# Will this change to a Trainium2 kernel pass its check?

The kernel runs 4 model parts in a row (aimv2, gmlpb, mamba370, rnnt) on the 8 cores of one Trainium2 chip. It is written with Tile and Bass and kept as a source tree under src/, which a build step joins into one file. The check builds it, runs it in the instruction-level simulator with the race detector on, and compares the outputs with a reference. The source before the change passes.

## The change

~~~diff
--- a/src/aimv2/dense.py
+++ b/src/aimv2/dense.py
@@ -8,7 +8,7 @@
 from src.gmlpb.loads import constants
 from src.gmlpb.position import Turn, pad
 from src.mamba370 import weights
-ISSUE = {1: "down01", 2: "win1", 4: "win2", 5: "win0"}
+ISSUE = {1: "down01", 2: "wout0"}
 def dense(k):
     nc = k.nc
     with section(k, "aimv2_dense"):
@@ -20,7 +20,7 @@
         own.last_root()
         c = own.sums(1)
         k.pe.hold(nc.sync, c)
-        k.stream.issue("wpg")
+        k.stream.issue("win2")
         ready = [own.last_turn(k.bank[6])]
         own.root()
         turn.tiles(k.bank[4:6], 0)
@@ -29,7 +29,6 @@
         gate_up.ahead(k, 0, (k.bank[0], k.bank[1]))
         ready += own.turn((k.bank[7], k.bank[6]))
         gate_up.ahead(k, 1, (k.bank[2], k.bank[3]))
-        k.stream.take(nc.vector)
         nc.scalar.preload_act_table_set(SILU)
         for _ in range(2):
             copied = turn.copy(nc.scalar, k.act)
@@ -41,8 +40,6 @@
                 k.stream.issue(ISSUE[g])
             if g == 1:
                 weights.halves(k)
-            if 2 <= g <= 4:
-                weights.fold(k, g - 2)
         ready = gate_up.gate_up(k, ready, behind)
         nc.scalar.preload_act_table_set(LN_EXP)
         k.act(nc.scalar.activation(k["hf"][:], k["hdt"][:, 1, :], ACT.Exp))
@@ -52,6 +49,7 @@
         counts = [first_sums(k, 0, bank, cols=cols, late=(gate_up.GROUPS[-1][0], ready[-1])) for bank, cols in pieces]
         sums = gate_up.later(k, 0, (k.bank[1], k.bank[2]))
         ready = dense_in.norm_in(k, [(lambda i=i, p=p: first_out(k, 0, *p, counts[i]), p[1]) for i, p in enumerate(pieces)], k.bank[4])
+        k.stream.issue("wpg")
         nc.scalar.preload_act_table_set(GELU)
         left = gate_up.later_out(k, 0, (k.bank[1], k.bank[2]), sums)
         k.io[0].hold(nc.tensor, rows)
--- a/src/common/outputs.py
+++ b/src/common/outputs.py
@@ -27,12 +27,10 @@
         return gather(k, ("y1_all", 768, 512, _tokens(k["y1"], ABC)))
 def store_early(k, y1):
     mark = k.nc.dram_tensor("mark", [1, 16], BF16)
-    behind = k.nc.sync.dma_start(out=mark[:, :], in_=k["recv5_1"][0:1, 0, 0, 0:16])
-    with k.tc.issue_after(behind.ins):
+    with k.tc.issue_after(k.nc.sync.dma_start(out=mark[:, :], in_=k["recv5_1"][0:1, 0, 0, 0:16]).ins):
         store(k, k.outs[1], y1[:])
-    return behind
-def late(k, behind):
-    with k.tc.issue_after(behind.ins):
+def late(k, after):
+    with k.tc.issue_after(after.ins):
         y0, = gather(k, ("y0_all", 768, 1024, _tokens(k["y0_0"], ABC)))
     store(k, k.outs[0][0:768, :], y0[:])
     y2, = gather(k, ("y2_all", 512, 1024, _tokens(k["y2"], AB)))
--- a/src/common/vectors.py
+++ b/src/common/vectors.py
@@ -11,6 +11,7 @@
     "ucols": (CONST + 1152, [128, 14], F32),
     "bsrep": (CONST + 768, [97, 192], BF16),
     "skip": (CONST + 4288, [128, 2], BF16),
+    "skipf": (CONST + 1216, [128, 2], F32),
     "hdt": (CONST + 4320, [128, 2, 4], BF16),
     "hf": (CONST + 4352, [128, 4], F32),
     "h0": (CONST + 1664, [SEQ, 512], BF16),
--- a/src/gmlpb/dense_out.py
+++ b/src/gmlpb/dense_out.py
@@ -3,6 +3,7 @@
 from src.common.pe import Feed, warm
 from src.common.section import behind, finished, section
 from src.mamba370.own import norm_in, turned
+from src.mamba370.weights import fold
 def dense_out(k):
     nc, pe, dve = k.nc, k.pe, k.dve
     with section(k, "gmlpb_out"):
@@ -21,7 +22,7 @@
                     dve.hold(nc.tensor, dve(nc.vector.tensor_tensor(prod[half, tiles], k["recv3_1"][half].rearrange("p (j i) t -> p i j t", i=2)[:, i], u[half, tiles], ALU.mult)))
             if g == 0:
                 dve.hold(nc.sync)
-                k.stream.issue("rback0")
+                k.stream.issue("down10")
             for t in range(4 * g, 4 * g + 4):
                 mm = nc.tensor.matmul(k.bank[5][0:ABC, :], prod[:, t, :], k[f"wout{t // 6}"][:, t % 6, :], start=False, stop=t == 11)
         c = pe(mm)
@@ -39,6 +40,7 @@
         first = first_sums(k, 1, k.bank[7], 0, 8)
         rest.drain()
         summed = pe.n
+        fold(k, 2)
         pe.hold(nc.vector, first)
         first_part(k, k.bank[7])
         release(k, 0)
--- a/src/gmlpb/spatial.py
+++ b/src/gmlpb/spatial.py
@@ -2,7 +2,7 @@
 from src.common.dims import ALU
 from src.common.section import behind, finished, section
 from src.gmlpb.config import parts
-from src.mamba370.weights import tap_diagonals
+from src.mamba370.weights import fold, tap_diagonals
 def spatial(k):
     nc, pe = k.nc, k.pe
     with section(k, "gmlpb_spatial"):
@@ -17,6 +17,7 @@
                     if not started:
                         started = True
                         pe.hold(nc.sync, pe(mm))
+                        k.stream.take(nc.vector)
                         k.stream.issue("wout1")
                 pe.hold(nc.vector, pe(mm))
                 out, off = (t.rearrange("p (c t) -> p c t", c=4) for t in (ps[:, 0:384], k["goff"][:, q, 384 * th:384 * th + 384]))
@@ -26,8 +27,10 @@
         for b in range(4):
             finished(k, f"bank{b}", (pe, pe.n), copied[b])
         behind(k)
-        k.dve.hold(nc.vector)
+        k.dve.hold(nc.scalar)
         tap_diagonals(k)
+        for part in range(2):
+            fold(k, part)
         sums = gate_up.later(k, 2, (k.bank[5], k.bank[6]))
         gate_up.later_out(k, 2, (k.bank[5], k.bank[6]), sums)
 
--- a/src/mamba370/sequence.py
+++ b/src/mamba370/sequence.py
@@ -1,6 +1,5 @@
-from src.aimv2.down import first_out, first_pieces
 from src.common.lanes import Steps
-from src.common.pe import Feed, warm
+from src.common.pe import warm
 from src.common.section import behind, finished, section
 from src.mamba370 import link, steps
 from src.mamba370.mix import Mix
@@ -73,27 +72,21 @@
         link.values(k, s, bank[7])
         mix.near(2)
         mix.product(0)
-        s.need(nc.tensor, "behind")
-        tail = Feed(first_pieces(k, 1, bank[0], 8))
-        tail.take(2)
         mix.cut(3)
         mix.join(1)
         mix.far(2)
         mix.product(1)
-        tail.take(2)
         p.silu("z1")
         p.tanh("z0")
         mix.near(3)
         mix.join(2)
         mix.far(3)
         mix.product(2)
-        tail.take(3)
         p.silu("z0")
         mix.finish(0)
         part.square(0)
         for t in range(4):
             part.product(t, 0)
-        tail.take(3)
         mix.join(3)
         mix.product(3)
         mix.finish(1)
@@ -116,8 +109,6 @@
             finished(k, f"send5_{i}", *[s.at[f"O{t}"] for t in tiles], *([s.at["Q"]] if i == 1 else []))
         k.stream.release("mwo", *s.at["Y7"])
         behind(k)
-        tail.drain()
-        first_out(k, 1, bank[0])
         s.need(nc.tensor, "O3")
         warm(k, k.bank[7], 1)
 
--- a/src/mamba370/weights.py
+++ b/src/mamba370/weights.py
@@ -1,9 +1,10 @@
-from src.common.dims import ALU
+from src.common.dims import ACT, ALU
 from src.common.vectors import column
 def halves(k):
     taps = column(k, "taps", 16)
     k.dve.hold(k.nc.vector)
     k.dve(k.nc.vector.tensor_scalar(taps, taps, 0.5, None, ALU.mult))
+    k.dve(k.nc.vector.tensor_copy(k["skipf"][:], k["skip"][:]))
     k.dve(k.nc.vector.tensor_scalar(k["ghalf"][:], column(k, "mamba370_g_a", 8)[:, 4:8], 0.5, None, ALU.mult))
 def fold(k, part):
     nc, dve, wf, cols = k.nc, k.dve, k["wf"], column(k, "mamba370_g_a", 8)
@@ -18,10 +19,10 @@
         last = nc.vector.scalar_tensor_tensor(wf[:, kt, lo:lo + n], src[:, kt + 4, 0:n], g[:, kt:kt + 1], wf[:, kt, lo:lo + n], ALU.mult, ALU.add)
     k.stream.release(name, dve, dve(last), last=part > 0)
 def tap_diagonals(k):
-    nc = k.nc
+    act, ident = k.nc.scalar.activation, k["ident"][:]
     for j in range(16):
-        last = nc.vector.tensor_scalar(k["dtap"][:, j, :], k["ident"][:], column(k, "taps", 16)[:, j:j + 1], None, ALU.mult)
+        last = act(k["dtap"][:, j, :], ident, ACT.Copy, scale=column(k, "taps", 16)[:, j:j + 1])
     for f in range(2):
-        last = nc.vector.tensor_scalar(k["dskip"][:, f, :], k["ident"][:], k["skip"][:, f:f + 1], None, ALU.mult)
-    k.dve(last)
+        last = act(k["dskip"][:, f, :], ident, ACT.Copy, scale=k["skipf"][:, f:f + 1])
+    k.act(last)
 
--- a/src/rnnt/last.py
+++ b/src/rnnt/last.py
@@ -1,4 +1,4 @@
-from src.aimv2.down import release, rest_out, rest_sums
+from src.aimv2.down import first_out, first_pieces, release, rest_out, rest_sums
 from src.common.dims import LN_EXP, SIGMOID
 from src.common.pe import Feed, warm
 from src.common.section import behind, finished, section
@@ -21,7 +21,8 @@
         ready = own.add(k, scale, k.bank[2], summed, "y2T0")
         driven = drive.drive(k, ready)
         k.pool.hold(nc.vector, padded)
-        at, rest = {}, Feed(rest_sums(k, k.bank[0], 8, 22))
+        at, left = {}, Feed(first_pieces(k, 1, k.bank[0], 8))
+        rest = Feed(rest_sums(k, k.bank[3], 8, 22))
         def between(i):
             if i in LOADS:
                 k.pe.hold(nc.sync)
@@ -30,22 +31,28 @@
                 at["rows"] = own.rows(k, at.get("second", ready), k.bank[2], f"y2T{i // 4}")
             if i in (1, 2):
                 at["sums"] = own.add_up(k, i + 1, k.bank[3])
-            if i:
+            left.take(4)
+            if i == 3:
+                at["left"] = k.pe.n
+            if i == 3:
+                k.dve.hold(nc.tensor, at["second"])
+            if i > 2:
                 rest.take(1)
-            if i == 7:
-                at["rest"] = k.pe.n
-                release(k, 1, 2)
             if i == 8:
                 mlp.early(k, k.dve.n)
             if i == 9:
-                warm(k, k.bank[3], 2)
+                at["rest"] = k.pe.n
+                release(k, 1, 2)
+                warm(k, k.bank[2], 2)
         def after(i):
             if i in (0, 4):
                 own.rows_out(k, at["rows"], k.bank[2], i // 4)
-            if i == 7:
-                rest_out(k, k.bank[0], at["rest"], "y0_1")
             if i == 2:
                 at["second"] = own.add(k, scale, k.bank[3], at["sums"], "y2T1")
+            if i == 3:
+                first_out(k, 1, k.bank[0], count=at["left"])
+            if i == 9:
+                rest_out(k, k.bank[3], at["rest"], "y0_1")
         end = loop.loop(k, driven, first_n, between, after)
         nc.scalar.preload_act_table_set(LN_EXP)
         end = mlp.mlp(k, end)
--- a/src/rnnt/mlp.py
+++ b/src/rnnt/mlp.py
@@ -19,7 +19,7 @@
     nc, pe, act, dve = k.nc, k.pe, k.act, k.dve
     x, wide = _input(k), lambda t: t.unsqueeze(1).to_broadcast([128, 4, 64])
     bo = column(k, "rnnt_b_o", 4).unsqueeze(2).to_broadcast([128, 4, 64])
-    warm(k, k.bank[3], 1)
+    warm(k, k.bank[2], 1)
     pe.hold(nc.vector, c)
     c = dve(nc.vector.tensor_tensor(k["rxb"][:], x, bo, ALU.add))
     dve(nc.vector.tensor_tensor(k["x3"][:], x, bo, ALU.add))
@@ -27,7 +27,7 @@
     for j in range(4):
         last = nc.tensor.matmul(k.bank[1][:, 0:64], k["ones"][:], k["rxb"][:, j, :], start=j == 0, stop=j == 3)
     c = pe(last)
-    warm(k, k.bank[3], 3)
+    warm(k, k.bank[2], 3)
     pe.hold(nc.vector, c)
     dve.hold(nc.vector)
     c = dve(nc.vector.scalar_tensor_tensor(k["xc"][:], wide(k.bank[1][:, 0:64]), -1 / DIM, k["x3"][:], ALU.mult, ALU.add))
@@ -46,7 +46,7 @@
     for part in ("rxb", "xlo"):
         for j in range(4):
             _rows(k, j // 2, slice(128 * (j % 2), 128 * (j % 2) + 128), k[part][:, j, :], k["ident"][:], part == "rxb" and j % 2 == 0)
-    warm(k, k.bank[3], 2)
+    warm(k, k.bank[2], 2)
     dve.hold(nc.vector, gained)
     g, b = k["xg"], column(k, "rnnt_b_m", 4)
     dve(nc.vector.tensor_tensor(g[:], g[:], wide(k["xrs"][:]), ALU.mult))
--- a/src/schedule.py
+++ b/src/schedule.py
@@ -10,19 +10,19 @@
 from src.mamba370.sequence import sequence
 from src.rnnt.last import last
 from src.rnnt import loads as rnnt_loads
-LOADS = [*gmlpb_loads.POSITION, *aimv2_loads.FIRST[:11], mamba_loads.W_IN[0], *aimv2_loads.FIRST[11:], *mamba_loads.W_IN[1:],
-         *aimv2_loads.DOWN[0], *gmlpb_loads.W_IN, *gmlpb_loads.W_OUT, aimv2_loads.DOWN[1][0], *mamba_loads.W_OUT, rnnt_loads.GATES[2],
-         *aimv2_loads.DOWN[1][1:], rnnt_loads.GATES[3], *rnnt_loads.GATES[:2], *rnnt_loads.DENSE]
-SLOT = [*range(13),
-        0, 13, 1,
-        2, 3,
-        4, 5, 6,
-        7, 0, 2,
-        14, 8,
-        9, 13, 2,
-        10, 11, 12,
-        7, 14,
-        1, 8, 0, 3, 4]
+LOADS = [*gmlpb_loads.POSITION, *aimv2_loads.FIRST, *gmlpb_loads.W_IN[:2], *aimv2_loads.DOWN[0], gmlpb_loads.W_IN[2], gmlpb_loads.W_OUT[0],
+         *mamba_loads.W_IN, gmlpb_loads.W_OUT[1], aimv2_loads.DOWN[1][0], *mamba_loads.W_OUT, *rnnt_loads.GATES[2:], *rnnt_loads.GATES[:2],
+         *aimv2_loads.DOWN[1][1:], *rnnt_loads.DENSE]
+SLOT = [*range(14), 1,
+        0, 2,
+        4, 5, 6, 7,
+        14,
+        8, 9, 3,
+        10, 11,
+        0,
+        2, 7, 8, 14,
+        12, 13,
+        1, 9, 10, 4, 11]
 def run(k):
     attention(k)
     turn = "R e S t -> S e R t"
@@ -36,9 +36,12 @@
     arrived = k.nc.gpsimd.tensor_copy(k["ghalf"][0:1, 0:1], k["recv4"][0:1, 0, 0, 0:1])
     early = outputs.gather_early(k, arrived)
     sequence(k)
-    for h in range(2):
-        exchange.send(k, *[(k[f"recv5_{i}"][:], k[f"send5_{i}"][:], "R p S q l -> S p R q l") for i in range(2 * h, 2 * h + 2)])
-    behind = outputs.store_early(k, *early)
+    part = lambda i: (k[f"recv5_{i}"][:], k[f"send5_{i}"][:], "R p S q l -> S p R q l")
+    exchange.send(k, part(0), part(1))
+    arrived = k.nc.gpsimd.tensor_copy(k["ghalf"][0:1, 1:2], k["recv5_1"][0:1, 0, 0, 0:1])
+    with k.tc.issue_after(arrived.ins):
+        exchange.send(k, part(2), part(3))
+    outputs.store_early(k, *early)
     last(k)
-    outputs.late(k, behind)
+    outputs.late(k, arrived)
 
~~~

## Review

The diff moves loads between slots in src/schedule.py, and adds skipf at CONST + 1216 in src/common/vectors.py. What else lies in the constants region in the bytes from CONST + 1216 on, and until when is it live?

~~~text
$ cat -n src/common/vectors.py | sed -n '1,70p'
1	import concourse.bass as bass
2	from src.common.arena import CONST
3	from src.common.dims import BF16, F32, SEQ
4	from src.common.pe import flip, flip_out
5	FIRST = {"gmlpb_g_a0": 0, "gmlpb_b_a0": 4, "mamba370_g_a": 8, "mamba370_g_o": 16, "taps": 18, "rnnt_g_m": 34, "rnnt_b_m": 38, "rnnt_b_mup": 42, "rnnt_b_in": 58, "rnnt_b_o": 70}
6	ROWS = 74
7	PLAN = {
8	    "rows": (CONST + 3488, [ROWS, 128], BF16),
9	    "cols": (CONST + 1280, [128, ROWS], F32),
10	    "urows": (CONST + 4032, [14, 128], BF16),
11	    "ucols": (CONST + 1152, [128, 14], F32),
12	    "bsrep": (CONST + 768, [97, 192], BF16),
13	    "skip": (CONST + 4288, [128, 2], BF16),
14	    "hdt": (CONST + 4320, [128, 2, 4], BF16),
15	    "hf": (CONST + 4352, [128, 4], F32),
16	    "h0": (CONST + 1664, [SEQ, 512], BF16),
17	    "ghalf": (CONST + 4640, [128, 4], F32),
18	}
19	def column(k, name, n):
20	    return k["cols"][:, FIRST[name]:FIRST[name] + n]
21	def load(k, lane, pid):
22	    nc, ins, rows = k.nc, k.ins, k["rows"]
23	    start = nc.gpsimd.dma_start
24	    for name, lo in FIRST.items():
25	        if name != "taps":
26	            src = ins[name].rearrange("(k p) -> k p", p=128)
27	            lane.dma(start(out=rows[lo:lo + src.shape[0], :], in_=src))
28	    taps, lo = ins["mamba370_taps"], FIRST["taps"]
29	    for f in range(2):
30	        lane.dma(start(out=rows[lo + 4 * f:lo + 4 * f + 4, :], in_=taps[:, bass.ds(pid * 256 + 128 * f, 128)]))
31	        lane.dma(start(out=rows[lo + 8 + 4 * f:lo + 12 + 4 * f, :], in_=taps[:, 2048 + 128 * f:2176 + 128 * f]))
32	    b_in = ins["gmlpb_b_in0"][0:1536]
33	    lane.dma(start(out=k["urows"][0:8, :], in_=b_in.rearrange("(c f) -> c f", f=192)[:, 0:128]))
34	    lane.dma(start(out=k["urows"][8:12, :].rearrange("j (h f) -> j h f", h=2), in_=b_in.rearrange("(j h f) -> j h f", h=2, f=192)[:, :, 128:192]))
35	    g, b = (ins[f"gmlpb_{n}_s0"][bass.ds(pid * 192, 192)] for n in "gb")
36	    lane.dma(start(out=k["urows"][12:13, :], in_=g[0:128].unsqueeze(0)))
37	    for i in range(2):
38	        lane.dma(start(out=k["urows"][13:14, 64 * i:64 * i + 64], in_=g[128:192].unsqueeze(0)))
39	    lane.dma(start(out=k["bsrep"][0:96, :], in_=b.partition_broadcast(96)))
40	    lane.dma(start(out=k["prow"][96:97, :], in_=ins["gmlpb_b_pos0"].rearrange("t o -> o t")))
41	    for h in range(4):
42	        out = k["skip"][64 * (h % 2):64 * (h % 2) + 64, h // 2:h // 2 + 1]
43	        lane.dma(start(out=out, in_=ins["mamba370_skip"][h:h + 1].partition_broadcast(64), allow_slow_non_contiguous=True))
44	    for i, n in enumerate(("dt_bias", "a_log")):
45	        lane.dma(start(out=k["hdt"][:, i, :], in_=ins[f"mamba370_{n}"].partition_broadcast(128)))
46	    lane.dma(start(out=k["h0"][:], in_=ins["rnnt_h0"]))
47	    return lane.n
48	def turn(k, banks):
49	    view, c = flip(k, banks[0], k["rows"], ROWS, 1)
50	    flip_out(k, k["cols"][:].unsqueeze(1), view, c)
51	    view, c = flip(k, banks[1], k["urows"], 14, 1)
52	    flip_out(k, k["ucols"][:].unsqueeze(1), view, c)
~~~

Lines 9 to 12 of src/common/vectors.py show ucols ending at CONST + 1152 + 56 = CONST + 1208, and cols starting at CONST + 1280, so within PLAN nothing meets skipf at 1216 to 1224; bsrep ends at 768 + 384 = 1152. Which other files place tiles by CONST, and where are the stream's slots, takes, issues, releases and its class?

~~~text
$ grep -rnE 'CONST \+|CONST =|CONST,|stream\.(issue|take|release)|stream =|class |SLOT|dict\(|first_pieces|k\["skip' src
src/main.py:27:    k.stream = Stream(k, schedule.LOADS, schedule.SLOT)
src/aimv2/down.py:5:def first_pieces(k, n, bank, lo=0, hi=TILES, cols=slice(0, 512), late=(TILES, 0)):
src/aimv2/down.py:16:    Feed(first_pieces(k, *args, **kwargs)).drain()
src/aimv2/down.py:40:            k.stream.release(f"down{n}{j}", k.pe, k.pe.n)
src/aimv2/norm.py:7:class Norm:
src/aimv2/project.py:5:class Own:
src/aimv2/project.py:27:                k.stream.release(f"wo{j}", k.pe, c)
src/aimv2/plan.py:2:from src.common.arena import CONST, EXTRA, RECV
src/aimv2/plan.py:26:    "mx": (CONST + 5216, [128, 10, 4], F32),
src/aimv2/plan.py:27:    "nm": (CONST + 5376, [128, 10], F32),
src/aimv2/plan.py:28:    "rinv": (CONST + 5440, [128, 12], F32),
src/aimv2/dense.py:17:        k.stream.issue("gu5")
src/aimv2/dense.py:23:        k.stream.issue("wpg")
src/aimv2/dense.py:32:        k.stream.take(nc.vector)
src/aimv2/dense.py:41:                k.stream.issue(ISSUE[g])
src/aimv2/attention.py:36:        ga, w, own_lane, vector_lane = k.io[TILES], dict(zip("kqv", k.io[TILES + 1:TILES + 4])), k.io[TILES + 4], k.io[TILES + 5]
src/aimv2/attention.py:43:        k.stream.issue("gate4")
src/aimv2/scores.py:4:class Scores:
src/aimv2/attend.py:7:class Attend:
src/aimv2/qkv.py:5:class Heads:
src/aimv2/gate_up.py:28:                k.stream.release(f"{m}{f // 4}", k.pe, k.pe.n)
src/aimv2/gate_up.py:30:                k.stream.release("gu5", k.pe, k.pe.n)
src/schedule.py:16:SLOT = [*range(13),
src/common/kit.py:4:class Banks:
src/common/kit.py:13:class Kit:
src/common/arena.py:5:CONST = 0
src/common/arena.py:9:SLOT = 8 * KB
src/common/arena.py:10:SLOTS = 14
src/common/arena.py:11:EXTRA = RING + SLOT * SLOTS
src/common/arena.py:12:class Arena:
src/common/stream.py:1:from src.common.arena import RING, SLOT, SLOTS
src/common/stream.py:4:class Stream:
src/common/stream.py:7:        self.lane = [Lane(k.tc, f"slot{s}") for s in range(SLOTS + 1)]
src/common/stream.py:24:        return self.k.place(name, RING + SLOT * s, shape)
src/common/lanes.py:1:class Lane:
src/common/lanes.py:17:class Ring:
src/common/lanes.py:30:class Steps:
src/common/consts.py:4:    "ident": (CONST, [128, 128], BF16),
src/common/consts.py:5:    "ones": (CONST + 256, [128, 128], BF16),
src/common/consts.py:6:    "causal": (CONST + 512, [128, 128], BF16),
(88 lines in all)
~~~

The grep listed src/common/stream.py with 14 slots plus one lane more, and no other CONST tile it printed reaches 1208 to 1224 (causal ends at 768, mx starts at 5216), which closes skipf's placement for the printed lines. How does Stream place slot 14, and what do issue, take and release order?

~~~text
$ cat -n src/common/stream.py | sed -n '1,75p'
1	from src.common.arena import RING, SLOT, SLOTS
2	from src.common.lanes import Lane
3	from src.common.section import finished
4	class Stream:
5	    def __init__(self, k, loads, slots):
6	        self.k, self.loads, self.next = k, loads, 0
7	        self.lane = [Lane(k.tc, f"slot{s}") for s in range(SLOTS + 1)]
8	        self.slot = {load[0]: s for load, s in zip(loads, slots, strict=True)}
9	        self.holder, self.freed = {}, set()
10	        self.credit, self.arrival = {}, {}
11	        k.lanes += self.lane
12	        k.loose |= set(self.lane)
13	    def restart(self):
14	        self.credit, self.arrival = {}, {}
15	    def take(self, engine):
16	        name, shape, _ = self.loads[self.next]
17	        s = self.slot[name]
18	        old = self.holder.get(s)
19	        assert old is None or old in self.freed, f"{name} would overwrite {old}, which is still in use"
20	        for lane, count in self.credit.pop(s, ()):
21	            lane.hold(engine, count)
22	        self.holder[s] = name
23	        self.next += 1
24	        return self.k.place(name, RING + SLOT * s, shape)
25	    def issue(self, upto):
26	        k = self.k
27	        while upto not in self.holder.values() or self.holder[self.slot[upto]] != upto:
28	            name, _, parts = self.loads[self.next]
29	            t, lane = self.take(k.nc.sync), self.lane[self.slot[name]]
30	            for where, src in parts(k):
31	                lane.dma(k.nc.sync.dma_start(out=t[where], in_=src))
32	            self.arrival[name] = lane.n
33	            finished(k, name, (lane, lane.n))
34	    def ready(self, engine, *names):
35	        for name in names:
36	            if name in self.arrival:
37	                self.lane[self.slot[name]].hold(engine, self.arrival[name])
38	    def release(self, name, lane, count, last=True):
39	        s = self.slot[name]
40	        arrived = [(self.lane[s], self.arrival[name])] if name in self.arrival else []
41	        finished(self.k, name, *arrived, (lane, count))
42	        if last:
43	            self.credit[s] = ((lane, count),)
44	            self.freed.add(name)
~~~

Stream.take (lines 15 to 24 of src/common/stream.py) places a tile without a DMA and makes the given engine wait for the slot's credit; it asserts the old holder freed. Which names and order do the load lists in the diff's src/schedule.py expand to, which releases and tile uses name them?

~~~text
$ grep -rnE '^(FIRST|DOWN|W_IN|W_OUT|GATES|DENSE|POSITION) = |^ +\(?f?"(w|gu|gate|down|u|wo|win|wout|m|r)[a-z0-9{}]*", \[|\("(win|wout|wf|wpg|rback|r|m)[a-z0-9]*", \[|lambda k: ' src
src/aimv2/loads.py:5:    return lambda k: [(ALL, k.ins[name][k0:k1, lo:lo + n].rearrange("(k p) n -> p k n", p=128))]
src/aimv2/loads.py:7:    return lambda k: [((ALL, i), k.ins[f"aimv2_w_{m}"][:, lo:lo + n].rearrange("(k p) n -> p k n", p=128)) for i, m in enumerate(("gate", "up"))]
src/aimv2/loads.py:9:    return lambda k: [((ALL, slice(0, cnt)), k.ins["aimv2_w_down"][1024 * j:1024 * j + 128 * cnt, 512 * n:512 * n + 512].rearrange("(k p) n -> p k n", p=128))]
src/aimv2/loads.py:10:FIRST = [(f"wo{j}", [128, 4, 1024], _cols("aimv2_w_o", 0, 1024, 512 * j, 512 * j + 512)) for j in range(2)]
src/aimv2/loads.py:14:DOWN = [[(f"down{n}{j}", [128, 8, 512], _down(n, j, cnt)) for j, cnt in enumerate((8, 8, 6))] for n in range(2)]
src/common/outputs.py:29:    mark = k.nc.dram_tensor("mark", [1, 16], BF16)
src/common/vectors.py:5:FIRST = {"gmlpb_g_a0": 0, "gmlpb_b_a0": 4, "mamba370_g_a": 8, "mamba370_g_o": 16, "taps": 18, "rnnt_g_m": 34, "rnnt_b_m": 38, "rnnt_b_mup": 42, "rnnt_b_in": 58, "rnnt_b_o": 70}
src/gmlpb/loads.py:5:    return lambda k: [(ALL, k.ins["gmlpb_w_in0"][:, 1024 * j:1024 * j + 1024].rearrange("(k p) n -> p k n", p=128))]
src/gmlpb/loads.py:23:POSITION = [(f"wp{h}", [ABC, 4, T], _w_pos(h)) for h in range(2)]
src/gmlpb/loads.py:24:W_IN = [(f"win{j}", [128, 4, 1024], _w_in(j)) for j in (1, 2, 0)]
src/gmlpb/loads.py:25:W_OUT = [(f"wout{h}", [128, 6, DIM], _w_out(h)) for h in range(2)]
src/mamba370/loads.py:11:W_IN = [("wzv", [128, 2, 8, 256], _zv), ("wpg", [128, 8, 260], _pg), ("wf", [128, 4, 772], None)]
src/mamba370/loads.py:12:W_OUT = [("mwo", [128, 2, 1024], _out)]
src/rnnt/drive.py:4:GATES = (("r", 0, 4), ("n", 2, 5), ("z", 1, 6))
src/rnnt/loads.py:3:    return lambda k: [((ALL, ALL, g), k.ins[name][256 * h:256 * h + 256, 512 * g:512 * g + 512].rearrange("(k p) n -> p k n", p=128)) for g in range(3)]
src/rnnt/loads.py:5:    return lambda k: [((ALL, ALL, slice(c, c + 256)), k.ins[name][k0:k1, lo + c:lo + c + 256].rearrange("(k p) n -> p k n", p=128)) for c in range(0, n, 256)]
src/rnnt/loads.py:6:GATES = [(f"rin{h}", [128, 2, 3, 512], _gates("rnnt_w_in", h)) for h in range(2)]
src/rnnt/loads.py:8:DENSE = [("rwo", [128, 4, 512], _plain("rnnt_w_o", 0, 512, 0, 512))]
~~~

The same question as before for the issue and release side, since the earlier list was cut at 40 lines: in which files below gmlpb, mamba370 and rnnt does the stream issue and release, and which tiles do these calls name?

~~~text
$ grep -rnE 'stream\.(issue|take|release|ready)|LOADS|ISSUE|def loads|parts_of|for g in range\(4\)' src
src/main.py:27:    k.stream = Stream(k, schedule.LOADS, schedule.SLOT)
src/aimv2/down.py:10:        k.stream.ready(nc.tensor, f"down{n}{f // 8}")
src/aimv2/down.py:31:            k.stream.ready(nc.tensor, f"down{n}{f // 8}")
src/aimv2/down.py:40:            k.stream.release(f"down{n}{j}", k.pe, k.pe.n)
src/aimv2/project.py:11:            k.stream.ready(nc.tensor, f"wo{h // 4}")
src/aimv2/project.py:27:                k.stream.release(f"wo{j}", k.pe, c)
src/aimv2/dense.py:11:ISSUE = {1: "down01", 2: "win1", 4: "win2", 5: "win0"}
src/aimv2/dense.py:17:        k.stream.issue("gu5")
src/aimv2/dense.py:23:        k.stream.issue("wpg")
src/aimv2/dense.py:32:        k.stream.take(nc.vector)
src/aimv2/dense.py:40:            if g in ISSUE:
src/aimv2/dense.py:41:                k.stream.issue(ISSUE[g])
src/aimv2/attention.py:43:        k.stream.issue("gate4")
src/aimv2/gate_up.py:20:            k.stream.ready(k.nc.tensor, name)
src/aimv2/gate_up.py:28:                k.stream.release(f"{m}{f // 4}", k.pe, k.pe.n)
src/aimv2/gate_up.py:30:                k.stream.release("gu5", k.pe, k.pe.n)
src/schedule.py:13:LOADS = [*gmlpb_loads.POSITION, *aimv2_loads.FIRST[:11], mamba_loads.W_IN[0], *aimv2_loads.FIRST[11:], *mamba_loads.W_IN[1:],
src/gmlpb/dense_in.py:28:        k.stream.ready(nc.tensor, name)
src/gmlpb/dense_in.py:53:            k.stream.ready(nc.tensor, *[name for name, *_ in pieces])
src/gmlpb/dense_in.py:61:        k.stream.release(f"win{j}", pe, pe.n)
src/gmlpb/dense_out.py:12:        k.stream.ready(nc.tensor, "wout0", "wout1")
src/gmlpb/dense_out.py:24:                k.stream.issue("rback0")
src/gmlpb/dense_out.py:29:            k.stream.release(f"wout{h}", pe, c)
src/gmlpb/offset.py:5:    k.stream.ready(nc.scalar, name)
src/gmlpb/offset.py:18:        k.stream.release(f"wp{h}", k.pool, c)
src/gmlpb/position.py:8:        k.stream.ready(g, name)
src/gmlpb/position.py:14:            k.stream.release(name, k.pool, c)
src/gmlpb/spatial.py:20:                        k.stream.issue("wout1")
src/mamba370/partial.py:10:        k.stream.ready(nc.vector, "mwo")
src/mamba370/sequence.py:19:        k.stream.issue("rup0")
src/mamba370/sequence.py:71:        k.stream.release("wf", k.pe, k.pe.n)
src/mamba370/sequence.py:117:        k.stream.release("mwo", *s.at["Y7"])
src/mamba370/weights.py:11:    k.stream.ready(nc.vector, name)
src/mamba370/weights.py:19:    k.stream.release(name, dve, dve(last), last=part > 0)
src/rnnt/drive.py:15:    k.stream.ready(nc.tensor, "rin0", "rin1")
src/rnnt/drive.py:25:        k.stream.release(f"rin{h}", pe, pe.n)
src/rnnt/last.py:7:LOADS = {0: "rup1", 1: "rdn0", 3: "rdn1"}
src/rnnt/last.py:26:            if i in LOADS:
src/rnnt/last.py:28:                k.stream.issue(LOADS[i])
src/rnnt/loop.py:26:    k.stream.ready(k.nc.tensor, "rback0", "rback1")
(45 lines in all)
~~~

Neither grep gave every expansion: the load entries of rback, rup and rdn are not printed. src/rnnt/last.py line 7 issues rdn1 at i = 3, while the diff's SLOT likely puts rdn1 on slot 11, which likely holds down10. Who releases down10, before or after that issue, and on which banks and counts do first_out and rest_sums act?

~~~text
$ cat -n src/aimv2/down.py | sed -n '1,60p'
1	from src.common.dims import ABC, ALU, D
2	from src.common.pe import Feed
3	from src.common.section import finished
4	TILES = 22
5	def first_pieces(k, n, bank, lo=0, hi=TILES, cols=slice(0, 512), late=(TILES, 0)):
6	    nc = k.nc
7	    for f in range(lo, hi):
8	        if f == late[0]:
9	            k.dve.hold(nc.tensor, late[1])
10	        k.stream.ready(nc.tensor, f"down{n}{f // 8}")
11	        last = nc.tensor.matmul(bank[0:ABC, cols], k["hid"][:, f, 0:ABC], k[f"down{n}{f // 8}"][:, f % 8, cols], start=f == lo, stop=f == hi - 1)
12	        if f == hi - 1:
13	            k.pe(last)
14	        yield
15	def first_sums(k, *args, **kwargs):
16	    Feed(first_pieces(k, *args, **kwargs)).drain()
17	    return k.pe.n
18	def first_part(k, bank):
19	    finished(k, ["x1_0", "x1p"], (k.dve, k.dve(k.nc.vector.tensor_tensor(k["x1p"][:], bank[0:ABC, :], k["x1_0"][:, 512:1024], ALU.add))))
20	def first_out(k, n, bank, cols=slice(0, 512), count=None):
21	    k.pe.hold(k.nc.vector, count)
22	    place = slice(512 * n + cols.start, 512 * n + cols.stop)
23	    x = k["x1p"][:, cols] if n else k["x1_0"][:, place]
24	    c = k.dve(k.nc.vector.tensor_tensor(k["y0_0"][:, place], bank[0:ABC, cols], x, ALU.add))
25	    finished(k, "y0_0", (k.dve, c))
26	    return c
27	def rest_sums(k, bank, lo, hi):
28	    nc = k.nc
29	    for f in range(lo, hi):
30	        for n in range(2):
31	            k.stream.ready(nc.tensor, f"down{n}{f // 8}")
32	            last = nc.tensor.matmul(bank[D * n:D * n + D, :], k["hid"][:, f, ABC:ABC + D], k[f"down{n}{f // 8}"][:, f % 8, :], start=f == lo, stop=f == hi - 1)
33	        if f == hi - 1:
34	            k.pe(last)
35	        if f % 2:
36	            yield
37	def release(k, *pieces):
38	    for j in pieces:
39	        for n in range(2):
40	            k.stream.release(f"down{n}{j}", k.pe, k.pe.n)
41	def rest_out(k, bank, count, name):
42	    k.pe.hold(k.nc.vector, count)
43	    finished(k, name, (k.dve, k.dve(k.nc.vector.tensor_tensor(k[name][:], bank[:], k["x1_1"][:], ALU.add))))
~~~

The companion question to the one on down10: in src/rnnt/last.py, in which order do between, after and the stream issues run around the hunks of the diff, and what do banks 0, 2 and 3 hold there?

~~~text
$ cat -n src/rnnt/last.py | sed -n '1,60p'
1	from src.aimv2.down import release, rest_out, rest_sums
2	from src.common.dims import LN_EXP, SIGMOID
3	from src.common.pe import Feed, warm
4	from src.common.section import behind, finished, section
5	from src.mamba370 import own
6	from src.rnnt import drive, loop, mlp
7	LOADS = {0: "rup1", 1: "rdn0", 3: "rdn1"}
8	def last(k):
9	    nc = k.nc
10	    with section(k, "last"):
11	        nc.scalar.preload_act_table_set(LN_EXP)
12	        drive.bias_columns(k)
13	        state = loop.first(k, k.bank[5])
14	        drive.biases(k, state)
15	        first_n = loop.early(k, state)
16	        padded = k.pool(nc.gpsimd.memset(k["trC"][:], 0.0))
17	        own.add_up(k, 0, k.bank[2])
18	        scale = own.scale(k, k.bank[3])
19	        summed = own.add_up(k, 1, k.bank[2])
20	        nc.scalar.preload_act_table_set(SIGMOID)
21	        ready = own.add(k, scale, k.bank[2], summed, "y2T0")
22	        driven = drive.drive(k, ready)
23	        k.pool.hold(nc.vector, padded)
24	        at, rest = {}, Feed(rest_sums(k, k.bank[0], 8, 22))
25	        def between(i):
26	            if i in LOADS:
27	                k.pe.hold(nc.sync)
28	                k.stream.issue(LOADS[i])
29	            if i in (0, 4):
30	                at["rows"] = own.rows(k, at.get("second", ready), k.bank[2], f"y2T{i // 4}")
31	            if i in (1, 2):
32	                at["sums"] = own.add_up(k, i + 1, k.bank[3])
33	            if i:
34	                rest.take(1)
35	            if i == 7:
36	                at["rest"] = k.pe.n
37	                release(k, 1, 2)
38	            if i == 8:
39	                mlp.early(k, k.dve.n)
40	            if i == 9:
41	                warm(k, k.bank[3], 2)
42	        def after(i):
43	            if i in (0, 4):
44	                own.rows_out(k, at["rows"], k.bank[2], i // 4)
45	            if i == 7:
46	                rest_out(k, k.bank[0], at["rest"], "y0_1")
47	            if i == 2:
48	                at["second"] = own.add(k, scale, k.bank[3], at["sums"], "y2T1")
49	        end = loop.loop(k, driven, first_n, between, after)
50	        nc.scalar.preload_act_table_set(LN_EXP)
51	        end = mlp.mlp(k, end)
52	        finished(k, "y3", (k.dve, end))
53	        behind(k)
~~~

down10 goes free with release(k, 0) of dense_out, which lines 37 to 40 of src/aimv2/down.py expand to down00 and down10, so rdn1 can take that slot. Seven pieces of rest_sums match i = 3 to 9. Open: bank 3 from i = 3. Which count does own.add return, and does it or the scale leave bank 3 to be read later?

~~~text
$ cat -n src/mamba370/own.py | sed -n '1,70p'
1	from src.common.dims import AB, ALU, BF16, CORES
2	from src.common.pe import flip, flip_out, mm
3	from src.common.norms import rstd
4	from src.common.section import finished
5	from src.mamba370.config import INNER
6	def norm_in(k, ready, bank):
7	    nc, dve, act, y, st = k.nc, k.dve, k.act, k["y1"], k["mstats"]
8	    dve.hold(nc.vector, ready)
9	    c = dve(nc.vector.scalar_tensor_tensor(k["mjunk"][:], y[0:AB, :], 1 / 512, y[0:AB, :], ALU.mult, ALU.mult, accum_out=st[0:AB, 0:1]))
10	    act.hold(nc.vector, rstd(k, st[0:AB, 1:2], st[0:AB, 0:1], [(dve, c)]))
11	    c = dve(nc.vector.tensor_scalar(k["hn"][:], y[0:AB, :], st[0:AB, 1:2], None, ALU.mult))
12	    dve.hold(nc.tensor, c)
13	    view, c = flip(k, bank, k["hn"][:], AB, 4)
14	    return flip_out(k, k["send4"][:], view, c)
15	def turned(k, ready, bank):
16	    k.dve.hold(k.nc.tensor, ready)
17	    view, c = flip(k, bank, k["y1"][0:AB, :], AB, 4)
18	    k.pe.hold(k.nc.scalar, c)
19	    return k.act(k.nc.scalar.copy(k["y1T"][:], view))
20	def scale(k, bank):
21	    for c in range(CORES):
22	        last = mm(k, bank[:, 0:AB], k["ones"][:], k["recv5_1"][:, c, 2, :], c == 0, c == CORES - 1)
23	    return rstd(k, k["mrs"][:], bank[:, 0:AB], [(k.pe, k.pe(last))], 1 / INNER)
24	def add_up(k, piece, bank):
25	    out = _tiles(bank)[:, 2 * (piece % 2):2 * (piece % 2) + 2]
26	    for c in range(CORES):
27	        last = mm(k, out, k["ident"][:], k[f"recv5_{piece}"][:, c, 0:2, :], piece % 2 == c == 0, c == CORES - 1)
28	    return k.pe(last)
29	def _tiles(bank):
30	    return bank[:, 0:4 * AB].rearrange("p (t a) -> p t a", t=4)
31	def add(k, scale, bank, count, name):
32	    nc, dve, part = k.nc, k.dve, k["mpart"]
33	    k.act.hold(nc.vector, scale)
34	    k.pe.hold(nc.vector, count)
35	    dve(nc.vector.tensor_tensor(part[:], _tiles(bank), k["mrs"][:].unsqueeze(1).to_broadcast([128, 4, AB]), ALU.mult))
36	    dve.hold(nc.vector)
37	    return dve(nc.vector.tensor_tensor(k[name][:], part[:], k["y1T"][:], ALU.add))
38	def rows(k, ready, bank, name):
39	    k.dve.hold(k.nc.tensor, ready)
40	    ps = bank[:].bitcast(BF16)
41	    for t in range(4):
42	        last = k.nc.tensor.transpose(ps[0:AB, 128 * t:128 * t + 128], k[name][:, t, :], k["ident"][:])
43	    return k.pe(last)
44	def rows_out(k, count, bank, half):
45	    k.pe.hold(k.nc.vector, count)
46	    finished(k, "y2", (k.dve, k.dve(k.nc.vector.tensor_copy(k["y2"][:, 512 * half:512 * half + 512], bank[:].bitcast(BF16)[0:AB, 0:512]))))
~~~

The companion question for the loop: which banks do the gates of src/rnnt/loop.py use, in what order do between and after run, and what does the tensor engine wait for before left writes bank 0 at i = 0 and warm writes bank 2 at i = 9?

~~~text
$ cat -n src/rnnt/loop.py | sed -n '1,80p'
1	from src.common.dims import ACT, ALU, SEQ, STEPS
2	from src.common.pe import flip, mm
3	from src.rnnt import drive
4	R, N, Z, DRIVE_N = 4, 1, 6, 5
5	BACK = ((R, 0), (N, 2), (Z, 1))
6	def _sums(k, bank, i):
7	    if bank == N:
8	        return k.bank[N][:, 0:4 * SEQ].rearrange("p (t b) -> p t b", t=4)
9	    return _slot(drive.sums(k, bank), i)
10	def _slot(t, i):
11	    return t[:, :, SEQ * i:SEQ * i + SEQ]
12	def _back(k, bank, gate, state, i):
13	    out = _sums(k, bank, i)
14	    for t in range(4):
15	        for kt in range(4):
16	            last = mm(k, out[:, t], k[f"rback{kt // 2}"][:, kt % 2, gate, 128 * t:128 * t + 128], state[:, kt, :], bank == N and t == kt == 0, kt == 3)
17	    return k.pe(last)
18	def first(k, bank):
19	    nc, dve = k.nc, k.dve
20	    view, c = flip(k, bank, k["h0"][:], SEQ, 4)
21	    k.pe.hold(nc.vector, c)
22	    dve(nc.vector.tensor_copy(k["h0T"][:], view))
23	    return dve(nc.vector.tensor_copy(k["state0"][:], view))
24	def early(k, ready):
25	    k.dve.hold(k.nc.tensor, ready)
26	    k.stream.ready(k.nc.tensor, "rback0", "rback1")
27	    return {bank: _back(k, bank, gate, k["h0T"], 0) for bank, gate in BACK}[N]
28	def loop(k, driven, first_n, between, after):
29	    nc, pe, act, dve = k.nc, k.pe, k.act, k.dve
30	    rg, zg, ng, rn, rn2, gap, part = (k[n] for n in ("rg", "zg", "ng", "rn", "rn2", "gap", "part"))
31	    done, moved = {R: driven["r"], N: max(first_n, driven["n"]), Z: driven["z"]}, 0
32	    for i in range(STEPS):
33	        old, new = k[f"state{i % 2}"], k[f"state{1 - i % 2}"]
34	        if i:
35	            dve.hold(nc.tensor, moved)
36	            done = {bank: _back(k, bank, gate, _slot(k["trC"], i - 1), i) for bank, gate in BACK}
37	        pe.hold(nc.scalar, done[R])
38	        c = act(nc.scalar.activation(rg[:], _sums(k, R, i), ACT.Sigmoid))
39	        act.hold(nc.vector, c)
40	        pe.hold(nc.vector, done[N])
41	        dve(nc.vector.tensor_tensor(rn[:], rg[:], _sums(k, N, i), ALU.mult))
42	        dve.hold(nc.vector)
43	        c = dve(nc.vector.tensor_tensor(rn2[:], rn[:], _sums(k, DRIVE_N, i), ALU.add))
44	        dve.hold(nc.scalar, c)
45	        c = act(nc.scalar.activation(ng[:], rn2[:], ACT.Tanh))
46	        pe.hold(nc.scalar, done[Z])
47	        read = act(nc.scalar.activation(zg[:], _sums(k, Z, i), ACT.Sigmoid))
48	        act.hold(nc.vector, c)
49	        dve(nc.vector.tensor_tensor(gap[:], old[:], ng[:], ALU.subtract))
50	        act.hold(nc.vector, read)
51	        dve.hold(nc.vector)
52	        dve(nc.vector.tensor_tensor(part[:], zg[:], gap[:], ALU.mult))
53	        dve.hold(nc.vector)
54	        moved = dve(nc.vector.tensor_tensor(_slot(k["trC"], i), ng[:], part[:], ALU.add))
55	        if i + 1 < STEPS:
56	            dve(nc.vector.tensor_tensor(new[:], ng[:], part[:], ALU.add))
57	        between(i)
58	        after(i)
59	    for h in range(2):
60	        k.stream.release(f"rback{h}", pe, pe.n)
61	    return moved
~~~

own.add reads bank 3 on the vector engine and returns its later add's count, which the new hold at i = 3 awaits before rest_sums: closed. rows_out at i = 4 precedes moved of i = 5 on vector, so warm on bank 2 at i = 9 waits. From the diff: ghalf is copied into by gpsimd when recv4 arrives, while fold(k, 2) moved into dense_out. Does fold stand before or after send4?

~~~text
$ cat -n src/gmlpb/dense_out.py | sed -n '6,60p'
6	def dense_out(k):
7	    nc, pe, dve = k.nc, k.pe, k.dve
8	    with section(k, "gmlpb_out"):
9	        nc.scalar.preload_act_table_set(LN_EXP)
10	        prod, y = k["prod"], k["y1"]
11	        u, row = k["uT"], slice(96, 97)
12	        k.stream.ready(nc.tensor, "wout0", "wout1")
13	        nc.tensor.matmul(k.bank[5][0:ABC, :], k["ones"][row, 0:ABC], k["brow"][row, 0:512], start=True, stop=False)
14	        for g in range(3):
15	            tiles = slice(4 * g, 4 * g + 4)
16	            if g < 2:
17	                dve.hold(nc.tensor, dve(nc.vector.tensor_tensor(prod[:, tiles], k["recv3_0"][:, tiles], u[:, tiles], ALU.mult)))
18	            else:
19	                for i in range(2):
20	                    half = slice(64 * i, 64 * i + 64)
21	                    dve.hold(nc.tensor, dve(nc.vector.tensor_tensor(prod[half, tiles], k["recv3_1"][half].rearrange("p (j i) t -> p i j t", i=2)[:, i], u[half, tiles], ALU.mult)))
22	            if g == 0:
23	                dve.hold(nc.sync)
24	                k.stream.issue("rback0")
25	            for t in range(4 * g, 4 * g + 4):
26	                mm = nc.tensor.matmul(k.bank[5][0:ABC, :], prod[:, t, :], k[f"wout{t // 6}"][:, t % 6, :], start=False, stop=t == 11)
27	        c = pe(mm)
28	        for h in range(2):
29	            k.stream.release(f"wout{h}", pe, c)
30	        pe.hold(nc.vector, c)
31	        added = dve(nc.vector.tensor_tensor(y[:], k.bank[5][0:ABC, :], k["y0_0"][:, 0:512], ALU.add))
32	        finished(k, "y1", (dve, added))
33	        rest = Feed(rest_sums(k, k.bank[0], 0, 8))
34	        rest.take(2)
35	        sent = norm_in(k, added, k.bank[6])
36	        finished(k, "send4", (dve, sent))
37	        copied = turned(k, added, k.bank[1])
38	        finished(k, "y1T", (k.act, copied))
39	        first = first_sums(k, 1, k.bank[7], 0, 8)
40	        rest.drain()
41	        summed = pe.n
42	        pe.hold(nc.vector, first)
43	        first_part(k, k.bank[7])
44	        release(k, 0)
45	        last = warm(k, k.bank[4], 1, 64)
46	        k.pool(nc.gpsimd.memset(k["pre"][:, :, 0:4], 0.0))
47	        rest_out(k, k.bank[0], summed, "x1_1")
48	        finished(k, ["bank0", "bank1", "bank5", "bank6", "bank7"], (pe, summed), (dve, dve.n), (k.act, copied))
49	        finished(k, "bank4", (pe, last))
50	        behind(k)
~~~

The companion question for the sections that the diff's files import: what do section, finished and behind order between an engine access inside a section and a Tile instruction outside, such as the gpsimd copy to ghalf?

~~~text
$ cat -n src/common/section.py | sed -n '1,80p'
1	from contextlib import contextmanager
2	@contextmanager
3	def section(k, name):
4	    for lane in k.lanes:
5	        lane.restart()
6	    k.stream.restart()
7	    k.used, k.early, done = {}, {}, {}
8	    with k.tc.tile_critical(name=name, done=done):
9	        yield
10	        ends = [(lane, lane.n) for lane in k.lanes if lane.n and lane not in k.loose]
11	        for tensor_name, tensor in k.used.items():
12	            for lane, count in k.early.get(tensor_name, ends):
13	                done.setdefault((lane.sem, count), []).append(tensor[:])
14	        for lane in k.lanes:
15	            if lane.n:
16	                done.setdefault((lane.sem, lane.n), [])
17	    k.used = None
18	def finished(k, names, *at):
19	    last = {}
20	    for lane, count in at:
21	        last[lane] = max(count, last.get(lane, 0))
22	    at = tuple(last.items())
23	    for n in [names] if isinstance(names, str) else names:
24	        k.early[n] = at
25	def behind(k):
26	    t = k["scrap"]
27	    k.dve(k.nc.vector.memset(t[0:1, 0:1], 0.0))
28	    k.act(k.nc.scalar.copy(t[32:33, 0:1], k["eps"][32:33, :]))
29	    if k.pool.n:
30	        k.pool.hold(k.nc.gpsimd)
31	        k.pool(k.nc.gpsimd.memset(t[64:65, 0:1], 0.0))
~~~

The diff puts fold in dense_out after send4 is finished; section gives a tensor used in it without an early entry the ends of the section. Whether fold(k, 2) uses ghalf was not seen. Two more sides stay open. Which groups do gate_up.later calls still need when wzv, wpg and wout1 are issued, and which lines of src/rnnt/mlp.py use banks 2 and 3?

~~~text
$ grep -rnE 'GROUPS|later\(|for f in (range|GR|g)|if f |if .*% 4|if last|\(f"(gate|up|\{)|"gu5"|k\.bank\[[23]\]|def early|def _rows|k\.bank\[[a-z]|next\(self' src
src/aimv2/down.py:7:    for f in range(lo, hi):
src/aimv2/down.py:8:        if f == late[0]:
src/aimv2/down.py:12:        if f == hi - 1:
src/aimv2/down.py:29:    for f in range(lo, hi):
src/aimv2/down.py:33:        if f == hi - 1:
src/aimv2/down.py:35:        if f % 2:
src/aimv2/norm.py:34:        ps = k.bank[i % 2][:].bitcast(BF16).rearrange("p (k n) -> p k n", k=8)
src/aimv2/norm.py:41:        out, ps = k["hT"][:, :, 128 * i:128 * i + 128], k.bank[i % 2][:].bitcast(BF16).rearrange("p (k n) -> p k n", k=8)
src/aimv2/project.py:13:                last = nc.tensor.matmul(k.bank[2][D * n:D * n + D, :], k["recv1b"][:, h, :], k[f"wo{h // 4}"][:, h % 4, 512 * n:512 * n + 512], start=h == 0, stop=h == 7)
src/aimv2/project.py:15:        k.dve.hold(nc.scalar, k.dve(nc.vector.tensor_tensor(k["x1_1"][:], k.bank[2][:], k["xo_1"][:], ALU.add)))
src/aimv2/project.py:20:            last = nc.tensor.matmul(k.bank[n][0:ABC, :], k["recv1a"][:, h, :], k[f"wo{h // 4}"][:, h % 4, cols], start=h == 0, stop=h == 7)
src/aimv2/project.py:23:        k.dve.hold(nc.scalar, k.dve(nc.vector.tensor_tensor(k["x1_0"][:, cols], k.bank[n][0:ABC, :], k["xo_0"][:, cols], ALU.add)))
src/aimv2/project.py:32:        c = k.pe(nc.tensor.matmul(k.bank[3][:, 0:1], k["fold"][:], st[:, 4:5], start=True, stop=True))
src/aimv2/project.py:33:        k.act.hold(nc.vector, rstd(k, st[:, 5:6], k.bank[3][:, 0:1], [(k.pe, c)]))
src/aimv2/dense.py:17:        k.stream.issue("gu5")
src/aimv2/dense.py:31:        gate_up.ahead(k, 1, (k.bank[2], k.bank[3]))
src/aimv2/dense.py:52:        counts = [first_sums(k, 0, bank, cols=cols, late=(gate_up.GROUPS[-1][0], ready[-1])) for bank, cols in pieces]
src/aimv2/dense.py:53:        sums = gate_up.later(k, 0, (k.bank[1], k.bank[2]))
src/aimv2/dense.py:56:        left = gate_up.later_out(k, 0, (k.bank[1], k.bank[2]), sums)
src/aimv2/dense.py:59:        done = dense_in.second_half(k, ready, [k.bank[b] for b in (0, 4, 1)], left)
src/aimv2/dense.py:66:        banks = [k.bank[b] for b in (3, 6, 7)]
src/aimv2/dense.py:71:        sums = gate_up.later(k, 1, (k.bank[2], k.bank[4]))
src/aimv2/dense.py:77:        end = gate_up.later_out(k, 1, (k.bank[2], k.bank[4]), sums)
src/aimv2/scores.py:11:        return self.k.bank[b]
src/aimv2/scores.py:20:        s.mark(f"R{t}_{j}", k.dve, k.nc.vector.tensor_reduce(k["mx"][:, t, j:j + 1], k.bank[self.bank[f"M{t}_{j}"]][:, 0:n], AX.X, ALU.max))
src/aimv2/scores.py:40:        s.mark(f"CN{b}", k.act, k.nc.scalar.copy(k[f"nmb{b % 2}"][:, 0:n], k.bank[self.bank[f"CP{b}"]][:, 0:n]))
src/aimv2/loads.py:12:    FIRST += [(f"{m}{_j}", [128, 8, 512], _cols(f"aimv2_w_{m}", 512 * _j, 512)) for m in ("gate", "up")]
src/aimv2/loads.py:13:FIRST += [("gu5", [128, 2, 8, 256], _two(2560, 256))]
src/aimv2/attend.py:18:            last = nc.tensor.matmul(k.bank[bank][:, 0:n], k["kT"][:, 128 * r:128 * r + 128], k["qT"][:, c0:c0 + n], start=True, stop=False)
src/aimv2/attend.py:25:            last = nc.tensor.matmul(k.bank[bank][:, 0:n], k["ones"][row, :], k[f"nmb{b % 2}"][row, 0:n], start=False, stop=True)
src/aimv2/attend.py:33:            last = nc.scalar.activation(k[f"pT{slot}"][:, 0:n], k.bank[bank][:, 0:n], ACT.Exp, scale=SCALE)
src/aimv2/attend.py:69:        ps = k.bank[self.scores.bank[f"PL{b}"]][:].bitcast(BF16)
src/aimv2/qkv.py:33:        if i % 4 == 0:
src/aimv2/gate_up.py:6:GROUPS = AHEAD + WHOLE + PART
src/aimv2/gate_up.py:10:    if f < 20:
src/aimv2/gate_up.py:13:    return "gu5", k["gu5"][:, which, :, 128 * (f - 20):128 * (f - 20) + 128]
src/aimv2/gate_up.py:16:    for f in range(f0, f0 + cnt):
src/aimv2/gate_up.py:24:            if f == f0 + cnt - 1 or f % 4 == 3:
src/aimv2/gate_up.py:26:        if free and (f % 4 == 3 or f == 21):
src/aimv2/gate_up.py:27:            for m in ("gate", "up") if f < 20 else ():
(81 lines in all)
~~~

The grep gave the gate and up entries and gu5 of FIRST (src/aimv2/loads.py lines 12 and 13). Of the group bounds it showed only GROUPS = AHEAD + WHOLE + PART, and it was cut before src/rnnt/mlp.py. Both points stay open and are weighed as such. Does the check on the changed kernel bear out that the lines read close the other hazards?

## Verdict

1. The change re-slots the weight stream, moves first_pieces of down1 into last, moves rest_sums from bank 0 to bank 3, and builds the diagonals on scalar.
2. Memory: ucols ends at CONST + 1152 + 56 = 1208, skipf takes 1216 to 1224, cols starts at 1280.
3. Slots: Stream.take asserts that the old holder is freed. rdn1 takes slot 11 after down10, which release(k, 0) in dense_out frees (down.py lines 37 to 40). Slots 9 and 10 hold up2 and gate3 first; whether gate3 is freed before wout1 is issued was not seen: open, likely freed by then.
4. ghalf: gpsimd writes it after recv4; whether fold(k, 2) in dense_out reads it was not seen. If it does, section gives it, as a used tensor without an early entry, the ends of all used lanes that are not loose, and the copy is likely ordered.
5. Bank 3, the heaviest risk: own.add at after(2) reads it on vector. At i = 3 the tensor engine's wait in the loop is for moved of i = 2, which is earlier. The new hold on at["second"], the count of own.add's second instruction, covers the read before rest_sums starts.
6. Counts: 14 pieces at 4 a step end at i = 3; 7 yields fill i = 3 to 9. Both counts are taken after the last matmul.
7. Bank 2: rows_out at i = 4 precedes later moved counts, so warm at i = 9 waits. The banks of mlp.early were not seen: open, likely harmless.
8. The lines read point to a pass.

Forecast: passes.

## The check

~~~text
tile_stack_aimv2_gmlpb_mamba370_rnnt.py: 52 modules, 2212 lines
Relative error of output 0 in the simulator: 3.362e-03
Relative error of output 1 in the simulator: 5.265e-03
Relative error of output 2 in the simulator: 7.131e-03
Relative error of output 3 in the simulator: 8.382e-03
1 passed
~~~

## What the pass rests on

The check passed, with relative errors from 3.362e-03 to 8.382e-03, so neither open point fired. The choice falls on the new hold on at["second"] in src/rnnt/last.py, since rest_sums now starts in bank 3, which own.add reads. Is that hold what orders the two, or does another wait cover them?

At i = 3 the tensor engine starts rest_sums in bank 3, which the first tensor_tensor of own.add (src/mamba370/own.py line 35) reads on vector in after(2). The loop's hold at i = 3 awaits moved of i = 2, issued on vector before that read. Among the tensor engine's waits seen before rest_sums starts at i = 3, only the hold on at["second"] awaits the read. Without it the matmul writes to bank 3 are not ordered after the vector read, so the race detector should report a write after read on bank 3.

~~~diff
--- a/src/rnnt/last.py
+++ b/src/rnnt/last.py
@@ -35,7 +35,7 @@
             if i == 3:
                 at["left"] = k.pe.n
             if i == 3:
-                k.dve.hold(nc.tensor, at["second"])
+                pass
             if i > 2:
                 rest.take(1)
             if i == 8:
~~~

Data race: the race detector stops the run with a RaceCondition on bank 3 between the rest_sums matmul on the tensor engine at i = 3 and the vector read of own.add.

~~~text
tile_stack_aimv2_gmlpb_mamba370_rnnt.py: 52 modules, 2212 lines
E   concourse.bass_interp.WorkerRaceCondition: Worker process crashed during simulation: 1 (exit code 1), 2 (exit code 1), 3 (exit code 1), 4 (exit code 1), 5 (exit code 1), 6 (exit code 1), 7 (exit code 1), 8 (exit code 1)
E   Worker 1 raised bass_rust.PsumBankConflict: PSUM bank conflict (core 0): PE WRITE(bank3) and the earlier DVE READ(bank3) both use PSUM bank 3, partitions 0-31, and nothing orders them: the earlier instruction is DVE instruction #248 and engine PE is only synchronized with DVE instructions through #246. Two engines may not access one 2048-byte PSUM bank within the same 32-partition quadrant at the same time, reads included and whether or not their bytes overlap (here partitions 0-127 on DVE and 0-63 on PE): the bank is one single-ported RAM per partition and the hardware does not arbitrate. On trn2 the NEFF runs to completion and NRT reports TRAINIUM_NC_ERROR_TYPE_PSUM_COLLISION (NRT_EXEC_COMPLETED_WITH_ERR, code 1004), a colliding read can return corrupted data and a colliding Activation or DVE write is mostly dropped; measured for every pairing of a PE write, an Activation read or write and a DVE read or write in one block, clean across quadrants and across banks. Order the two with a semaphore wait, or put them on different banks. (neuron-cc's scheduler fences such pairs, in a 
E   Prior Instruction I-3920 : DVE TensorTensor wait:S[pe]>=248 out=[dt.float32@timed_kernel/mpart_3654_set:[[256, 128], [1, 256]]] in=[dt.float32@bank3_set:[[512, 128], [1, 256]], dt.float32@timed_kernel/mrs_3640_set:[[64, 128], [0, 4], [1, 64]]] op=AluOpType.mult  update:S[dve]++1 layer=timed_kernel
E   Current Instruction I-3998 :  PE Matmult wait:S[slot5]>=32 out=[dt.float32@bank3_set:[[512, 64], [1, 512]]] in=[dt.bfloat16@timed_kernel/down01_1640_set:[[4096, 128], [1, 512]], dt.bfloat16@timed_kernel/hid_1517_set+1376:[[3520, 128], [1, 64]]] start_tensor_calc=True stop_tensor_calc=False tile_size=(128, 64) tile_position=(0, 0)  layer=timed_kernel
E   Prior READ AP: PhysicalAccessPattern(ap=[[512, 128], [1, 256]], offset=0, dtype=dt.float32, dynamic_ap_info=None, memref='bank3', memsetref='bank3_set', shape_register=None, bass_ap=None)
E   Current WRITE AP: PhysicalAccessPattern(ap=[[512, 64], [1, 512]], offset=0, dtype=dt.float32, dynamic_ap_info=None, memref='bank3', memsetref='bank3_set', shape_register=None, bass_ap=None)
E   Prior Instruction Traceback:
E     File "test_sim_stack_aimv2_gmlpb_mamba370_rnnt.py", line 1161, in test_tile_stack_aimv2_gmlpb_mamba370_rnnt
E       _rtest()
E     File "test_sim_stack_aimv2_gmlpb_mamba370_rnnt.py", line 867, in test_tile_stack_aimv2_gmlpb_mamba370_rnnt
E       _ret = tile_stack_aimv2_gmlpb_mamba370_rnnt_kernel(tc, ins, outs)
E     File "src/main.py:28, in tile_stack_aimv2_gmlpb_mamba370_rnnt_kernel
E       schedule__run(k)
E     File "src/schedule.py:45, in schedule__run
E       rnnt_last__last(k)
E     File "src/rnnt/last.py:56, in rnnt_last__last
E       end = rnnt_loop__loop(k, driven, first_n, between, after)
E     File "src/rnnt/loop.py:58, in rnnt_loop__loop
E       after(i)
E     File "src/rnnt/last.py:51, in after
E       at["second"] = mamba370_own__add(k, scale, k.bank[3], at["sums"], "y2T1")
E     File "src/mamba370/own.py:35, in mamba370_own__add
E       dve(nc.vector.tensor_tensor(part[:], mamba370_own___tiles(bank), k["mrs"][:].unsqueeze(1).to_broadcast([128, 4, common_dims__AB]), common_dims__ALU.mult))
E   Current Instruction Traceback:
E     File "test_sim_stack_aimv2_gmlpb_mamba370_rnnt.py", line 1161, in test_tile_stack_aimv2_gmlpb_mamba370_rnnt
E       _rtest()
E     File "test_sim_stack_aimv2_gmlpb_mamba370_rnnt.py", line 867, in test_tile_stack_aimv2_gmlpb_mamba370_rnnt
E       _ret = tile_stack_aimv2_gmlpb_mamba370_rnnt_kernel(tc, ins, outs)
E     File "src/main.py:28, in tile_stack_aimv2_gmlpb_mamba370_rnnt_kernel
E       schedule__run(k)
E     File "src/schedule.py:45, in schedule__run
E       rnnt_last__last(k)
E     File "src/rnnt/last.py:56, in rnnt_last__last
E       end = rnnt_loop__loop(k, driven, first_n, between, after)
E     File "src/rnnt/loop.py:57, in rnnt_loop__loop
E       between(i)
E     File "src/rnnt/last.py:40, in between
E       rest.take(1)
E     File "src/common/pe.py:27, in take
E       next(self.queue[0])
E     File "src/aimv2/down.py:32, in aimv2_down__rest_sums
E       last = nc.tensor.matmul(bank[common_dims__D * n:common_dims__D * n + common_dims__D, :], k["hid"][:, f, common_dims__ABC:common_dims__ABC + common_dims__D], k[f"down{n}{f // 8}"][:, f % 8, :], start=f == lo, stop=f == hi - 1)
E   (The other workers' errors are in this exception's `raised`, and on stderr.)
1 failed
~~~

## Why

In src/rnnt/last.py the changed kernel starts rest_sums in bank 3 at i = 3, after own.add reads that bank on the vector engine in after(2). The tensor engine's wait in the loop at i = 3 is for moved of i = 2, issued before that read; the hold on at["second"] covers it. With that hold removed, worker 1 raised PsumBankConflict: PE was synchronized with DVE only through #246, and the read was #248. The two runs do not isolate the new slots, the scalar diagonals or the moved fold.

To carry away: where the next tensor write to bank 3 after own.add's read stood behind a wait for a vector count at or past that read, the check passed; where it stood behind an earlier count, it failed.

Read before the verdict: src/common/vectors.py:1-70, src/common/stream.py:1-75, src/aimv2/down.py:1-60, src/rnnt/last.py:1-60, src/mamba370/own.py:1-70, src/rnnt/loop.py:1-80, src/gmlpb/dense_out.py:6-60, src/common/section.py:1-80.
